# Will this change to a Trainium2 kernel pass its check?

The kernel runs 3 model parts in a row (glmedge, zamba, falcon3) on the 8 cores of one Trainium2 chip. It is written with Tile and Bass and kept as a source tree under src/, which a build step joins into one file. The check builds it, runs it in the instruction-level simulator with the race detector on, and compares the outputs with a reference. The source before the change passes.

## The change

~~~diff
--- a/src/falcon3/keys.py
+++ b/src/falcon3/keys.py
@@ -3,16 +3,15 @@
 from src.falcon3.config import BATCH, CACHE, HEAD
 from src.falcon3.plan import KEYS, KEYS_T
 PAIRS = BATCH // 4
-def load_pair(k, f, half, n):
-    raw = k.arena.tile(KEYS[half], [P, 2, 2 * HEAD], BF16, f"keys{half}", n)
-    first = 2 * (PAIRS * half + n)
-    source = f.cached("k_past", slice(first, first + 2))
-    k.stream.load(raw, *((raw[:, b, :], source[:, b, :]) for b in range(2)))
-    return raw
+def load_half(k, f, half):
+    f.raw_keys[half] = [k.arena.tile(KEYS[half], [P, 2, 2 * HEAD], BF16, f"keys{half}", n) for n in range(PAIRS)]
+    for n, raw in enumerate(f.raw_keys[half]):
+        first = 2 * (PAIRS * half + n)
+        source = f.cached("k_past", slice(first, first + 2))
+        k.stream.load(raw, *((raw[:, b, :], source[:, b, :]) for b in range(2)))
 def turn_keys(k, f, half):
+    raw = f.raw_keys[half]
     f.keys[half] = k.arena.tile(KEYS_T[half], [P, BATCH // 2, 2, CACHE], BF16, f"keys_t{half}")
-    raw = [load_pair(k, f, half, n) for n in range(PAIRS)]
-    yield 20000
     for n in range(PAIRS):
         yield 3000
         bank = k.arena.single("keys_bank", BF16)[:].rearrange("p (n f) -> p n f", n=8)
--- a/src/falcon3/plan.py
+++ b/src/falcon3/plan.py
@@ -15,7 +15,7 @@
 ROWS_T, SENT = Place("temp_a", 7840), Place("temp_a", 3072)
 class Falcon3:
     def __init__(self, k):
-        self.k, self.w, self.keys = k, k.of(NAME), {}
+        self.k, self.w, self.keys, self.raw_keys = k, k.of(NAME), {}, {}
     def tile(self, place, shape, dtype, name):
         return self.k.arena.tile(place, shape, dtype, name)
     def load_vectors(self):
--- a/src/schedule.py
+++ b/src/schedule.py
@@ -20,7 +20,7 @@
         layer.load_vectors()
     k.vectors.load("pair")
     g.load_own()
-def attention_part(k, g, z):
+def attention_part(k, g, z, f):
     loom, attend, due = k.loom, [], k.exchange.due
     def turn_x(i, *on_dve):
         for half in range(2):
@@ -33,7 +33,7 @@
     turn_x(1, False, True)
     loom.weave(qkv.project(k, g, 1), *attend)
     loom.until(lambda: attend[0].done, *attend)
-    k.stream.release(4, behind=k.exchange.last)
+    k.stream.release(12)
     attend.append(Side(attention.attend(k, g, 1, lambda: prologue.squares(k, g, 2))))
     loom.weave(qkv.project(k, g, 2), *attend)
     attend.append(Side(attention.attend(k, g, 2)))
@@ -41,9 +41,11 @@
     loom.reach(due["a", 0], *attend)
     loom.weave(wo.attention_out(k, g, 0), attend[1])
     wo.second_norm(k, g, 0)
+    k.stream.release()
+    loom.until(lambda: attend[1].done and attend[2].done, *attend)
+    keys.load_half(k, f, 0)
     z.load_weights()
-    k.stream.release(behind=k.exchange.last)
-    loom.until(lambda: attend[1].done and attend[2].done, *attend)
+    k.stream.release()
     loom.weave(wo.attention_out(k, g, 1))
     wo.second_norm(k, g, 1)
     def last_tile():
@@ -88,7 +90,8 @@
         yield from end
 def zamba_part(k, g, z, f, sides):
     loom = k.loom
-    turned = Side(keys.turn_keys(k, f, 1))
+    keys.load_half(k, f, 1)
+    turned = Side(keys.turn_keys(k, f, 1), 15000)
     ends, before = [turned], []
     def first_output():
         yield from zamba_finish.finish(k, z, 0, g.x2[0])
@@ -127,7 +130,7 @@
     g, z, f = Glmedge(k), Zamba(k), Falcon3(k)
     with k.tc.manual_schedule(engines=ENGINES):
         loads(k, g, z, f)
-        sides = mlp_part(k, g, z, f, attention_part(k, g, z))
+        sides = mlp_part(k, g, z, f, attention_part(k, g, z, f))
         f.load_weights()
         k.loom.stream.wait = 0
         zamba_part(k, g, z, f, sides)
~~~

## Review

The change moves raw key loads and alters stream releases in src/schedule.py. What does src/schedule.py show of the order of loads, releases and weaves?

~~~text
$ cat -n src/schedule.py | sed -n '1,80p'
1	from concourse import mybir
2	from src.common.tables import LOG_EXP
3	from src.common.weave import Side
4	from src.falcon3 import chain as falcon3_chain, keys, rope as falcon3_rope
5	from src.falcon3.plan import Falcon3
6	from src.glmedge import attention, finish as glmedge_finish, mlp, prologue, qkv, wo
7	from src.glmedge.plan import Glmedge
8	from src.zamba import chain, finish as zamba_finish, inproj, out
9	from src.zamba.plan import Zamba
10	ENGINES = {getattr(mybir.EngineType, name) for name in ("PE", "Activation", "DVE", "Pool", "SP")}
11	MLP = ((0, 0), (1, 0), (2, 0), (0, 1), (1, 1), (2, 1), (0, 2), (1, 2), 0, (2, 2), 1, 2)
12	def loads(k, g, z, f):
13	    k.tables.use(LOG_EXP)
14	    g.load_first()
15	    g.load_rest()
16	    k.stream.release(4)
17	    k.read_rank()
18	    k.read_early_rank()
19	    for layer in (g, z, f):
20	        layer.load_vectors()
21	    k.vectors.load("pair")
22	    g.load_own()
23	def attention_part(k, g, z):
24	    loom, attend, due = k.loom, [], k.exchange.due
25	    def turn_x(i, *on_dve):
26	        for half in range(2):
27	            prologue.turn_x(k, g, i, half, on_dve[half])
28	    turn_x(0, True, False)
29	    prologue.squares(k, g, 0)
30	    loom.weave(qkv.project(k, g, 0))
31	    attend.append(Side(attention.attend(k, g, 0, lambda: prologue.squares(k, g, 1), lambda: turn_x(2, True, True))))
32	    attend[0].pass_time(0)
33	    turn_x(1, False, True)
34	    loom.weave(qkv.project(k, g, 1), *attend)
35	    loom.until(lambda: attend[0].done, *attend)
36	    k.stream.release(4, behind=k.exchange.last)
37	    attend.append(Side(attention.attend(k, g, 1, lambda: prologue.squares(k, g, 2))))
38	    loom.weave(qkv.project(k, g, 2), *attend)
39	    attend.append(Side(attention.attend(k, g, 2)))
40	    k.vectors.take_pairs()
41	    loom.reach(due["a", 0], *attend)
42	    loom.weave(wo.attention_out(k, g, 0), attend[1])
43	    wo.second_norm(k, g, 0)
44	    z.load_weights()
45	    k.stream.release(behind=k.exchange.last)
46	    loom.until(lambda: attend[1].done and attend[2].done, *attend)
47	    loom.weave(wo.attention_out(k, g, 1))
48	    wo.second_norm(k, g, 1)
49	    def last_tile():
50	        yield k.exchange.left(("a", 2))
51	        yield from wo.attention_out(k, g, 2, side=True)
52	        yield 900
53	        wo.second_norm(k, g, 2)
54	    return Side(last_tile())
55	def mlp_part(k, g, z, f, last):
56	    loom = k.loom
57	    def constants():
58	        while not last.done:
59	            yield 500
60	        k.vectors.load("column", "row")
61	        yield 12000
62	        k.vectors.turn()
63	        z.make_constants()
64	        f.make_constants()
65	    def turned(i, third):
66	        yield 1500
67	        mlp.turn_hidden(k, g, i, third)
68	    sides, turns = [last, Side(constants()), Side(keys.turn_keys(k, f, 0), 40000)], {}
69	    for step in MLP:
70	        if isinstance(step, tuple):
71	            loom.weave(mlp.gate_up(k, g, *step), *sides)
72	            turns[step] = Side(turned(*step))
73	            sides.append(turns[step])
74	        else:
75	            loom.until(lambda: turns[step, 2].done, *sides)
76	            loom.weave(mlp.down(k, g, step), *sides)
77	            sides.append(Side(finished(k, g, z, step)))
78	    return sides
79	def finished(k, g, z, i):
80	    end = glmedge_finish.finish(k, g, i)
~~~

Those lines showed the order in attention_part and mlp_part. What places, sizes and offsets does src/falcon3/plan.py set for KEYS and KEYS_T?

~~~text
$ cat -n src/falcon3/plan.py | sed -n '1,70p'
1	from src.common.arena import Place
2	from src.common.stream import Weight
3	from src.common.types import ALU, BF16, P, WIDTH
4	from src.falcon3.config import BATCH, FIRST, HEAD, HEADS, NAME, STEP
5	WQ, WK, WV, WO = Place("gate_up", 0), Place("gate_up", 16384), Place("gate_up", 24576), Place("gate_up", 32768)
6	VALUES, KEYS_T = Place("down", 0), (Place("wo", 0), Place("down", 16384))
7	SEL, SEL_X, BY_ROW = Place("const", 3968), Place("const", 4000), Place("const", 4224)
8	KEYS = Place("temp_b", 0, 2048, 4), Place("temp_a", 0, 2048, 4)
9	BY_COS, BY_SIN, TURNED, V_NEW, PART = (Place("temp_a", at) for at in (0, 1024, 2048, 2560, 0))
10	Q_SPREAD, SCORES, PROBS = Place("temp_a", 4096), Place("temp_a", 4096), Place("temp_a", 5152)
11	X_T, OUT = Place("temp_a", 6144), Place("temp_a", 6144)
12	Q_T, K_NEW, DIAGONAL, P_NEW, MIX_T, FACTOR, STATS, SQUARES, PROBS_T = (
13	    Place("temp_a", at) for at in (7168, 7296, 7360, 7424, 7488, 7616, 7680, 7712, 5696)
14	)
15	ROWS_T, SENT = Place("temp_a", 7840), Place("temp_a", 3072)
16	class Falcon3:
17	    def __init__(self, k):
18	        self.k, self.w, self.keys = k, k.of(NAME), {}
19	    def tile(self, place, shape, dtype, name):
20	        return self.k.arena.tile(place, shape, dtype, name)
21	    def load_vectors(self):
22	        w, v = self.w, self.k.vectors
23	        v.pair("g_a_falcon", w["g_a"])
24	        for name in ("cos", "sin"):
25	            v.spread(name, w[name][0, :])
26	    def make_constants(self):
27	        nc = self.k.nc
28	        self.cos, self.sin = self.k.vectors.on_all("cos"), self.k.vectors.on_all("sin")
29	        nc.vector.memset(self.cos[96:, :], 1.0)
30	        nc.vector.memset(self.sin[96:, :], 0.0)
31	        self.by_row = self.tile(BY_ROW, [P, HEADS, 4, 4], BF16, "by_row")
32	        self.sel, self.sel_x = self.tile(SEL, [P, 4, 4], BF16, "sel"), self.tile(SEL_X, [P, 2, BATCH], BF16, "sel_x")
33	        self._ones(self.by_row, [[-16, HEADS], [-36, 4], [-1, 4]], 0)
34	        self._ones(self.sel, [[-36, 4], [-1, 4]], 0)
35	        self._ones(self.sel, [[-36, 4], [-1, 4]], -16, clear=False)
36	        self._ones(self.sel_x, [[-STEP * BATCH, 2], [-STEP, BATCH]], -FIRST)
37	    def _ones(self, tile, pattern, base, clear=True):
38	        if clear:
39	            self.k.nc.vector.memset(tile[:], 0.0)
40	        self.k.nc.gpsimd.affine_select(
41	            out=tile[:], in_=tile[:], compare_op=ALU.not_equal, fill=1.0, base=base, pattern=pattern, channel_multiplier=1
42	        )
43	    def load_weights(self):
44	        k, w = self.k, self.w
45	        self.wq, self.wk, self.wv = (
46	            Weight(k, at, f"f{name}", WIDTH, n, 2, "pair") for at, name, n in ((WQ, "wq", HEADS * HEAD), (WK, "wk", HEAD), (WV, "wv", HEAD))
47	        )
48	        for weight, name in ((self.wq, "w_q"), (self.wk, "w_k"), (self.wv, "w_v")):
49	            weight.add("falcon3 qkv", w[name])
50	        self.values = []
51	        for first in range(0, BATCH, 4):
52	            tile = self.tile(Place(VALUES.region, VALUES.offset + first * 1024), [P, 4, 2 * HEAD], BF16, f"values{first}")
53	            source = self.cached("v_past", slice(first, first + 4))
54	            k.stream.add("falcon3 values", tile, *((tile[:, b, :], source[:, b, :]) for b in range(4)))
55	            self.values.append(tile)
56	        self.wo = Weight(k, WO, "fwo", HEADS * HEAD, WIDTH, 1)
57	        self.wo.add("falcon3 out", w["w_o"])
58	    def cached(self, name, batches):
59	        return self.w[name][batches].rearrange("b o (p n) e -> p b (o n e)", p=P)
~~~

src/falcon3/plan.py imports Weight from src/common/stream.py. What do load, release, need and add do there with queues and semaphores?

~~~text
$ cat -n src/common/stream.py | sed -n '1,80p'
1	from collections import deque
2	from concourse import mybir
3	from src.common.arena import Place
4	from src.common.types import BF16, P
5	DEPTH, RUN = 16, 512
6	SHORT = 4
7	RATE = 400.0
8	BEHIND = mybir.DependencyInfo(mybir.DependencyClass.Sync, mybir.DependencyReason.DATA)
9	class Stream:
10	    def __init__(self, k):
11	        self.k, self.turn, self.queue, self.rate = k, 0, deque(), RATE
12	        self.ring = [k.tc.alloc_semaphore(f"stream_{n}") for n in range(DEPTH)]
13	        self.short = [k.tc.alloc_semaphore(f"short_{n}") for n in range(SHORT)]
14	        self.mark = None
15	    def load(self, tile, *pieces, run=RUN, ring=None):
16	        ring = ring or self.ring
17	        sem = ring[self.turn % len(ring)]
18	        self.turn += 1
19	        with self.k.tc.tile_critical(name=f"load_{self.turn}", done={(sem, 16 * len(pieces)): [tile]}) as section:
20	            for dst, src in pieces:
21	                self.k.nc.sync.dma_start(dst, src, max_dma_last_dim=run).then_inc(sem, 16)
22	        return section
23	    def add(self, label, tile, *pieces, run=RUN):
24	        self.queue.append((label, tile, pieces, run))
25	    def _next(self, follow=None):
26	        _, tile, pieces, run = self.queue.popleft()
27	        section = self.load(tile, *pieces, run=run, ring=self.short)
28	        if follow:
29	            self.k.tc.add_manual_dep(section, follow, BEHIND, reason="the stream follows PE, or lets a send pass")
30	        return sum(dst.nbytes() for dst, _ in pieces)
31	    def flow(self):
32	        while True:
33	            yield self._next(self.mark) / self.rate if self.queue else 500
34	    def release(self, count=None, behind=None):
35	        for _ in range(count or len(self.queue)):
36	            self._next(behind)
37	            behind = None
38	    def need(self, label):
39	        while any(one[0] == label for one in self.queue):
40	            self._next(self.mark)
41	class Weight:
42	    VIEWS = {"tile": "(n p) c -> p n c", "run": "(p n) c -> p n c", "pair": "(r p j) c -> p r j c"}
43	    def __init__(self, k, place, name, rows, columns, each, order="tile"):
44	        self.k, self.each, self.order, self.tiles = k, each, order, []
45	        for first in range(0, rows // P, each):
46	            at = Place(place.region, place.offset + first * columns * 2)
47	            self.tiles.append(k.arena.tile(at, [P, each, columns], BF16, f"{name}_{first}"))
48	    def loads(self, source):
49	        pairs = self.order == "pair"
50	        view = source.rearrange(self.VIEWS[self.order], p=P, **({"j": 2} if pairs else {}))
51	        step = self.each // 2 if pairs else self.each
52	        for i, tile in enumerate(self.tiles):
53	            to = tile[:].rearrange("p (r j) c -> p r j c", j=2) if pairs else tile[:]
54	            yield tile, (to, view[:, i * step : i * step + step])
55	    def add(self, label, source):
56	        for tile, piece in self.loads(source):
57	            self.k.stream.add(label, tile, piece)
58	    def __getitem__(self, at):
59	        n, columns = at if isinstance(at, tuple) else (at, slice(None))
60	        return self.tiles[n // self.each][:, n % self.each, columns]
61	    def tiles_of(self, first, last):
62	        return self.tiles[first // self.each : -(-last // self.each)]
63	def in_turn(*each):
64	    for loads in zip(*each):
65	        yield from loads
~~~

Place names temp_a and temp_b hold the raw keys. Which lines of src place other tiles in temp_b?

~~~text
$ grep -rnE temp_b src
src/common/arena.py:16:    "temp_b": 23072,
src/zamba/plan.py:8:U, INTER, TAPS_D, SKIP_D = (Place("temp_b", at) for at in (0, 3872, 14592, 19712))
src/zamba/plan.py:9:VAL_T, GATED = Place("temp_b", 4896), Place("temp_b", 4896)
src/zamba/plan.py:10:PUT, GET = Place("temp_b", 5920, 256, TILES), Place("temp_b", 6688)
src/zamba/plan.py:11:VAL_DT, MIX_T, DECAYED = Place("temp_b", 6944), Place("temp_b", 6944), Place("temp_b", 7968, 1024, 2)
src/zamba/plan.py:12:STEPS, FADE, CROSS = Place("temp_b", 10016), Place("temp_b", 10016), Place("temp_b", 12064)
src/zamba/plan.py:13:FACTOR_ROW, DIAGONAL, DECAYS = Place("temp_b", 12832, 512, 2), Place("temp_b", 13856), Place("temp_b", 14368)
src/zamba/plan.py:14:SILU_Z, SMALL, STATS = Place("temp_b", 20736, 1024, 2), Place("temp_b", 22784, 32, 5), Place("temp_b", 14464, 32, 4)
src/glmedge/plan.py:10:STATS, FACTORS = Place("temp_b", 14080, 32, 16), Place("const", 4064, 32, TILES)
src/glmedge/plan.py:11:QK, TURNED_QK, BY_COS, BY_SIN = (Place("temp_b", at) for at in (0, 1536, 2304, 3072))
src/glmedge/plan.py:12:V, K_T, Q_T = Place("temp_b", 3840, 256, TILES), Place("temp_b", 4608), Place("temp_b", 5376, 512, 2)
src/glmedge/plan.py:13:PROBS, PROBS_T, MIXED = Place("temp_b", 6400, 1536, 2), Place("temp_b", 9472, 1536, 2), Place("temp_b", 12544, 512, TILES)
src/falcon3/plan.py:8:KEYS = Place("temp_b", 0, 2048, 4), Place("temp_a", 0, 2048, 4)
~~~

src/common/stream.py shows one turn counter shared by a ring of 16 and a short ring of 4, and behind as a dependency of the first load. Which loads does src/glmedge/plan.py queue, in which order and places?

~~~text
$ cat -n src/glmedge/plan.py | sed -n '1,80p'
1	from concourse import bass
2	from src.common.arena import Place
3	from src.common.stream import Weight
4	from src.common.types import BF16, F32, KT, OWN, P, TILES, WIDTH
5	from src.glmedge.config import HIDDEN, NAME, THIRD
6	WQ, WK, WV = Place("qkv", 0), Place("qkv", 8192), Place("qkv", 12288)
7	WO, GATE_UP, DOWN = Place("wo", 0), Place("gate_up", 0, 2048, 24), Place("down", 0)
8	X, X_OWN = Place("down", 0, 4096, TILES), Place("temp_a", 7680)
9	COS, SIN, GAIN, GAIN_RAW = (Place("const", at) for at in (3456, 3648, 3840, 3904))
10	STATS, FACTORS = Place("temp_b", 14080, 32, 16), Place("const", 4064, 32, TILES)
11	QK, TURNED_QK, BY_COS, BY_SIN = (Place("temp_b", at) for at in (0, 1536, 2304, 3072))
12	V, K_T, Q_T = Place("temp_b", 3840, 256, TILES), Place("temp_b", 4608), Place("temp_b", 5376, 512, 2)
13	PROBS, PROBS_T, MIXED = Place("temp_b", 6400, 1536, 2), Place("temp_b", 9472, 1536, 2), Place("temp_b", 12544, 512, TILES)
14	SILU, HID, HID_T = Place("temp_a", 0, 512, 2), Place("temp_a", 1024, 512, 4), Place("temp_a", 3072, 1536, TILES)
15	class GateUp:
16	    def __init__(self, k):
17	        self.k = k
18	        self.tiles = [k.arena.tile(GATE_UP, [P, 2, 2, THIRD], BF16, "gate_up", n) for n in range(3 * KT // 2)]
19	    def add(self, gate, up):
20	        for n, tile in enumerate(self.tiles):
21	            third, pair = n // (KT // 2), n % (KT // 2)
22	            columns = slice(third * THIRD, third * THIRD + THIRD)
23	            view = lambda source: source[pair * 2 * P : (pair + 1) * 2 * P, columns].rearrange("(p j) c -> p j c", j=2)
24	            self.k.stream.add("gate and up", tile, *((tile[:, :, s, :], view(source)) for s, source in enumerate((gate, up))))
25	    def __getitem__(self, at):
26	        third, n = at
27	        return self.tiles[third * KT // 2 + n // 2][:, n % 2].rearrange("p s c -> p (s c)")
28	    def tiles_of(self, third, first, last):
29	        return self.tiles[(third * KT + first) // 2 : (third * KT + last) // 2]
30	class Glmedge:
31	    def __init__(self, k):
32	        self.k, self.w = k, k.of(NAME)
33	        tile = k.arena.tile
34	        self.x = [tile(X, [P, WIDTH], BF16, "x", i) for i in range(TILES)]
35	        self.x_own = tile(X_OWN, [P, TILES, OWN], BF16, "x_own")
36	        self.wq, self.wk, self.wv = (Weight(k, at, name, WIDTH, n, 8, "run") for at, name, n in ((WQ, "wq", 256), (WK, "wk", P), (WV, "wv", P)))
37	        self.wo = Weight(k, WO, "wo", WIDTH, OWN, 8)
38	        self.gate_up = GateUp(k)
39	        self.down = Weight(k, DOWN, "down", HIDDEN, WIDTH, 1)
40	        self.cos, self.sin = tile(COS, [P, TILES, 32], BF16, "cos"), tile(SIN, [P, TILES, 32], BF16, "sin")
41	        self.k_t = tile(K_T, [P, TILES * P], BF16, "k_t")
42	        self.v, self.x1, self.factor, self.factor_m, self.qk, self.hid, self.hid_t = {}, {}, {}, {}, {}, {}, {}
43	        self.rounded, self.x2 = {}, {}
44	    def stat(self, n, width=1, place=STATS):
45	        return self.k.arena.tile(place, [P, width], F32, "stat", n)
46	    def load_first(self):
47	        k, w = self.k, self.w
48	        load = lambda *args: k.stream.load(*args, run=4096)
49	        load(self.x[0], (self.x[0][:], w["x"][:P, :]))
50	        raw = k.arena.tile(GAIN_RAW, [P, KT], BF16, "gain_raw")
51	        self.gain = k.arena.tile(GAIN, [P, KT], F32, "gain")
52	        load(raw, (raw[:], w["g_a"].rearrange("(p n) -> p n", p=P)))
53	        k.nc.vector.tensor_copy(self.gain[:], raw[:])
54	        for tile, name in ((self.cos, "cos"), (self.sin, "sin")):
55	            load(tile, (tile[:], w[name].rearrange("(i p) c -> p i c", p=P)))
56	        first, second = zip(*(tuple(weight.loads(w[name])) for weight, name in ((self.wq, "w_q"), (self.wk, "w_k"), (self.wv, "w_v"))))
57	        for tile, piece in (*first, *second):
58	            load(tile, piece)
59	        for i in range(1, TILES):
60	            load(self.x[i], (self.x[i][:], w["x"][i * P : i * P + P, :]))
61	    def load_vectors(self):
62	        self.k.vectors.pair("g_m", self.w["g_m"])
63	    def load_own(self):
64	        own = self.w["x"][:, bass.ds(self.k.early_rank * OWN, OWN)].rearrange("(i p) c -> p i c", p=P)
65	        self.k.nc.gpsimd.dma_start(self.x_own[:], own)
66	    def load_rest(self):
67	        k, w = self.k, self.w
68	        for tile, piece in self.wo.loads(w["w_o"]):
69	            k.stream.load(tile, piece)
70	        self.gate_up.add(w["w_gate"], w["w_up"])
71	        self.down.add("down", w["w_down"])
~~~

The load path issues on nc.sync. Which other lines of src issue on nc.sync, use the exchange's last, or add manual dependencies and semaphores?

~~~text
$ grep -rnE 'nc\.sync|\.last\b|add_manual_dep|tile_critical|alloc_semaphore|BEHIND|stream\.(load|add|short|ring|mark)|remote|dma_start' src
src/schedule.py:36:    k.stream.release(4, behind=k.exchange.last)
src/schedule.py:45:    k.stream.release(behind=k.exchange.last)
src/common/stream.py:8:BEHIND = mybir.DependencyInfo(mybir.DependencyClass.Sync, mybir.DependencyReason.DATA)
src/common/stream.py:12:        self.ring = [k.tc.alloc_semaphore(f"stream_{n}") for n in range(DEPTH)]
src/common/stream.py:13:        self.short = [k.tc.alloc_semaphore(f"short_{n}") for n in range(SHORT)]
src/common/stream.py:19:        with self.k.tc.tile_critical(name=f"load_{self.turn}", done={(sem, 16 * len(pieces)): [tile]}) as section:
src/common/stream.py:21:                self.k.nc.sync.dma_start(dst, src, max_dma_last_dim=run).then_inc(sem, 16)
src/common/stream.py:29:            self.k.tc.add_manual_dep(section, follow, BEHIND, reason="the stream follows PE, or lets a send pass")
src/common/stream.py:57:            self.k.stream.add(label, tile, piece)
src/common/root.py:22:            cc.remote_dma(words(of_rank(rank)), words(src), remote_sem=lane, pid=root.pnc, routing_id=root.rid, dma_engine_mask=mask)
src/common/root.py:36:                    self.k.nc.sync.dma_start(out, arrived)
src/common/vectors.py:33:                self.k.nc.gpsimd.dma_start(dst, src)
src/common/exchange.py:16:        self.used, self.loom, self.due, self.last = 0, loom, {}, None
src/common/exchange.py:32:        inc = self.cc.remote_dma_broadcast_einops(words(dst), words(src), remote_sem=lane, **how)
src/common/exchange.py:34:        self.last = self.cc.last_trigger.ins.name
src/common/pipeline.py:4:        self.filled, self.by_act, self.by_dve = (k.tc.alloc_semaphore(f"pipe_{name}") for name in ("filled", "by_act", "by_dve"))
src/common/pipeline.py:8:        with self.k.tc.tile_critical(name=f"pipe_{self.turn}", done=done) as section:
src/common/pipeline.py:15:        self.k.stream.mark = section.name
src/common/kernel.py:26:        self.rank = self.nc.sync.partition_id()
src/zamba/inproj.py:33:        k.stream.mark = nc.tensor.matmul(z.steps[i], k.exchange.operand(i, n), z.wdt[:, n, :], start=n == 0, stop=n == KT - 1).ins.name
src/zamba/inproj.py:36:        k.stream.mark = nc.tensor.matmul(bank[:, :P], z.wbc[:, n, :], k.exchange.operand(i, n), start=n == 0, stop=n == KT - 1).ins.name
src/zamba/inproj.py:45:            k.stream.mark = k.nc.tensor.matmul(to, w, k.exchange.operand(i, n), start=n == 0, stop=n == KT - 1).ins.name
src/zamba/plan.py:67:        k, w, add = self.k, self.w, self.k.stream.add
src/glmedge/plan.py:24:            self.k.stream.add("gate and up", tile, *((tile[:, :, s, :], view(source)) for s, source in enumerate((gate, up))))
src/glmedge/plan.py:48:        load = lambda *args: k.stream.load(*args, run=4096)
src/glmedge/plan.py:65:        self.k.nc.gpsimd.dma_start(self.x_own[:], own)
src/glmedge/plan.py:69:            k.stream.load(tile, piece)
src/glmedge/wo.py:8:        k.stream.mark = nc.tensor.matmul(bank[:, :OWN], mixed, g.wo[n], start=n == 0, stop=n == KT - 1).ins.name
src/glmedge/qkv.py:12:                k.stream.mark = nc.tensor.matmul(bank[:, at], x, w[n], start=first, stop=last, skip_group_check=True).ins.name
src/falcon3/plan.py:54:            k.stream.add("falcon3 values", tile, *((tile[:, b, :], source[:, b, :]) for b in range(4)))
src/falcon3/keys.py:10:    k.stream.load(raw, *((raw[:, b, :], source[:, b, :]) for b in range(2)))
~~~

src/glmedge/plan.py queues gate_up tiles and then down tiles, whose region also holds x. How does src/common/kernel.py set the stream's flow and its wait?

~~~text
$ cat -n src/common/kernel.py | sed -n '1,70p'
1	from src.common.arena import Arena
2	from src.common.consts import Consts
3	from src.common.exchange import Exchange
4	from src.common.pipeline import Pipeline
5	from src.common.root import Root
6	from src.common.stream import Stream
7	from src.common.tables import Tables
8	from src.common.vectors import Vectors
9	from src.common.weave import Loom, Side
10	class Kernel:
11	    def __init__(self, tc, ins, outs, stack):
12	        self.tc, self.nc, self.ins, self.outs = tc, tc.nc, ins, outs
13	        self.arena = Arena(tc, stack)
14	        self.consts = Consts(self.nc, self.arena)
15	        self.loom = Loom()
16	        self.exchange = Exchange(tc, self.arena, stack, self.loom)
17	        self.root = Root(self)
18	        self.tables = Tables(self.nc)
19	        self.stream = Stream(self)
20	        self.pipe = Pipeline(self)
21	        self.loom.stream = Side(self.stream.flow(), 1e9)
22	        self.vectors = Vectors(self)
23	    def read_early_rank(self):
24	        self.early_rank = self.nc.gpsimd.partition_id()
25	    def read_rank(self):
26	        self.rank = self.nc.sync.partition_id()
27	    def of(self, layer):
28	        return {name.removeprefix(layer + "_"): t for name, t in self.ins.items() if name.startswith(layer + "_")}
~~~

Kernel.py sets the stream's wait to 1e9, so the flow likely sends nothing before src/schedule.py resets it. Counting loads puts keys 0 on slots of the ring of 16 (12 initial loads, 2 for wo, then the queue). What do the docs say of a semaphore reused by tile_critical's done map?

~~~text
$ grep -rnE 'done=|done map|`done`|same semaphore|reuse[sd]? .*sem|sem.* reuse|clears? (it|the sem)' docs
(library or docs, not printed)
~~~

Wo.py takes part in the weave after load_half(0), and its weights were loaded on ring slots 12 and 13 by the count. Which tiles and memory does src/glmedge/wo.py read and write after load_half(0)?

~~~text
$ cat -n src/glmedge/wo.py | sed -n '1,60p'
1	from src.common.residual import ROUNDED, X1, send_turned
2	from src.common.types import ALU, BF16, F32, KT, OWN, P
3	def attention_out(k, g, i, side=False):
4	    nc = k.nc
5	    bank = k.arena.wide("wo") if side else k.arena.main(2 - 2 * i, "wo")
6	    for n in range(KT):
7	        mixed = k.exchange.a[i][:, n // 2, n % 2 * P : n % 2 * P + P]
8	        k.stream.mark = nc.tensor.matmul(bank[:, :OWN], mixed, g.wo[n], start=n == 0, stop=n == KT - 1).ins.name
9	        if not side:
10	            yield OWN
11	    rounded = k.arena.tile(ROUNDED, [P, OWN], BF16, "x1_bf16", i)
12	    nc.vector.tensor_tensor(rounded[:], bank[:, :OWN], g.x_own[:, i, :], ALU.add)
13	    g.rounded[i] = rounded
14	    g.x1[i] = k.arena.tile(X1, [P, OWN], F32, "x1", i)
15	    nc.vector.tensor_tensor(g.x1[i][:], bank[:, :OWN], g.x_own[:, i, :], ALU.add)
16	def second_norm(k, g, i):
17	    send_turned(k, i, g.rounded[i], k.vectors.own("g_m"))
~~~

Wo.py reads x_own up to the last tile and takes no temp_b. The docs grep named line 118 and several below it in docs/trainium-docs/programming-models/02-tile.md; what do they say of shared semaphores?

~~~text
$ cat -n docs/trainium-docs/programming-models/02-tile.md | sed -n '116,166p'
(library or docs, not printed)
~~~

For sections with done=, the tile page says that Tile keeps one running count of a listed semaphore to the end of the context and holds back an increment until the section before has reached its count; increments from other cores are excepted. Key loads for half 0 follow attend[2] in emission. Which of the tiles in temp_b does src/glmedge/attention.py use, where does it send from, and where does it yield?

~~~text
$ cat -n src/glmedge/attention.py | sed -n '1,70p'
1	from src.common.softmax import softmax
2	from src.common.transposes import turn
3	from src.common.types import BF16, P
4	from src.glmedge.config import HEADS, SCALE
5	from src.glmedge.plan import MIXED, PROBS, PROBS_T
6	from src.glmedge.rope import rotate, to_dimensions
7	def probabilities(k, g, i, q_t):
8	    nc = k.nc
9	    seen = (i + 1) * P
10	    scores = k.arena.wide("scores")[:].rearrange("p (h s) -> p h s", h=HEADS)
11	    for h in range(HEADS):
12	        nc.tensor.matmul(scores[:, h, :seen], q_t[:, h, :], g.k_t[:, :seen], start=True, stop=False)
13	        nc.tensor.matmul(scores[:, h, i * P : seen], k.consts.ident[:], k.consts.hide[:], start=False, stop=True)
14	    probs = k.arena.tile(PROBS, [P, HEADS, 384], BF16, "probs", i)
15	    softmax(k, probs[:, :, :seen], scores[:, :, :seen], g.stat(4 + i, 4), SCALE)
16	    return probs
17	def attend(k, g, i, on_act=lambda: None, on_dve=lambda: None):
18	    nc = k.nc
19	    turned = rotate(k, g, i)
20	    yield 500
21	    q_t = to_dimensions(k, g, i, turned)
22	    yield 500
23	    probs = probabilities(k, g, i, q_t)
24	    on_act()
25	    yield 2000
26	    bank = k.arena.single("probs_t", BF16)[:].rearrange("p (n f) -> p n f", n=8)
27	    turn(nc, k.consts, bank, [probs[:, h, s * P : s * P + P] for s in range(i + 1) for h in range(HEADS)])
28	    probs_t = k.arena.tile(PROBS_T, [P, 6, P], BF16, "probs_t", i)
29	    nc.vector.tensor_copy(probs_t[:, : 2 * i + 2, :], bank[:, : 2 * i + 2, :])
30	    on_dve()
31	    yield 500
32	    mix = k.arena.single("mix")
33	    for s in range(i + 1):
34	        both = probs_t[:, 2 * s : 2 * s + 2, :].rearrange("p h f -> p (h f)")
35	        nc.tensor.matmul(mix[:, : 2 * P], g.v[s][:], both, start=s == 0, stop=s == i)
36	    mixed = k.arena.tile(MIXED, [P, 2 * P], BF16, "mixed", i)
37	    nc.scalar.copy(mixed[:], mix[:, : 2 * P])
38	    k.exchange.gather(("a", i), k.exchange.a[i][:, :, : 2 * P], mixed[:])
~~~

The key turns now come earlier. Does turn_hidden in src/glmedge/mlp.py take and copy its bank in one step, and what does it read from temp_a?

~~~text
$ cat -n src/glmedge/mlp.py | sed -n '12,62p'
12	    g.factor_m[i] = g.stat(i, place=FACTORS)
13	    rstd_of_parts(k, g.factor_m[i][:], sums(k.exchange.b[i][:]), WIDTH, EPS)
14	def gate_up(k, g, i, third):
15	    nc, pipe, turns = k.nc, k.pipe, len(g.hid)
16	    if third == 0:
17	        factor(k, g, i)
18	    bank = k.arena.next_main("gate_up")
19	    silu = k.arena.tile(SILU, [P, THIRD], BF16, "silu", turns)
20	    hid = g.hid[i, third] = k.arena.tile(HID, [P, THIRD], BF16, "hid", turns)
21	    gate, up = bank[:, :THIRD], bank[:, THIRD:]
22	    def evacuate():
23	        factor = g.factor_m[i]
24	        pipe.act(lambda: nc.scalar.activation(silu[:], gate, ACT.Silu, scale=factor[:]))
25	        pipe.dve(lambda: nc.vector.scalar_tensor_tensor(hid[:], up, factor[:], silu[:], ALU.mult, ALU.mult), after_act=1)
26	        return {(pipe.by_act, 1): [], (pipe.by_dve, 1): [factor, bank, silu, hid]}
27	    for first in range(0, KT, EACH):
28	        products = [
29	            (bank[:], k.exchange.operand(i, n), g.gate_up[third, n], n == 0, n == KT - 1) for n in range(first, first + EACH)
30	        ]
31	        used = [k.exchange.b[i], *g.gate_up.tiles_of(third, first, first + EACH)]
32	        if first + EACH < KT:
33	            pipe.piece(products, used + [bank])
34	        else:
35	            k.tables.use(SILU_SET)
36	            pipe.piece(products, used, evacuate)
37	        yield 2 * THIRD * EACH
38	def turn_hidden(k, g, i, third):
39	    if third == 0:
40	        g.hid_t[i] = k.arena.tile(HID_T, [P, BLOCKS, P], BF16, "hid_t", i)
41	    bank = k.arena.single("hid_t", BF16)[:].rearrange("p (n f) -> p n f", n=8)
42	    turn(k.nc, k.consts, bank, [g.hid[i, third][:, :P], g.hid[i, third][:, P:]])
43	    copy = k.nc.scalar.copy if third % 2 else k.nc.vector.tensor_copy
44	    copy(g.hid_t[i][:, 2 * third : 2 * third + 2, :], bank[:, :2, :])
45	def down(k, g, i):
46	    pipe, hid_t = k.pipe, g.hid_t[i]
47	    partial = k.arena.tile(PARTIAL, [P, CORES, OWN + 2], BF16, "partial", i)
48	    for c in range(4):
49	        bank = k.arena.next_main("down")
50	        out = partial[:, 2 * c : 2 * c + 2, :OWN]
51	        products = [(bank[:], hid_t[:, m, :], g.down[m, slice(512 * c, 512 * c + 512)], m == 0, m == BLOCKS - 1) for m in range(BLOCKS)]
52	        evacuate = lambda: pipe.copy_out(c % 2, out, bank[:].rearrange("p (s c) -> p s c", s=2), [bank, partial])
53	        pipe.piece(products, [hid_t, *g.down.tiles], evacuate)
54	        yield 512 * BLOCKS
55	    k.exchange.scatter(("a", i), k.exchange.a[i][:, :, :OWN], partial[:, :, :OWN])
~~~

In src/glmedge/mlp.py turn_hidden takes, fills and copies its bank in one step, and down reads hid_t.

## Verdict

1. The change loads raw keys earlier, turns them earlier, releases 12 queued loads instead of 4, and drops both manual dependencies on the last send.
2. Queue: 24 gate_up tiles and likely 6 down tiles; 4 and 12 leave 14, so the queue is not empty. kernel.py line 21 waits 1e9, so the flow takes none before src/schedule.py resets it. release(12) reaches gate_up tiles; x in the down region is overwritten after squares(2), issued in attend[1].
3. Half 0 in temp_b 0 to 8192 overlaps QK, V, K_T, Q_T and PROBS. Attention emits their uses before load_half, so Tile orders the DMA. MIXED starts at 12544. The turn now needs 40000 plus 4 times 3000, sooner than before.
4. Half 1 in temp_a 0 to 8192 overlaps SILU, HID, HID_T and x_own. The last mlp.down and wo.py lines 12 and 15 precede it in emission.
5. Semaphores: half 0 moves to likely slots 12 to 15, of which 12 and 13 also carried wo. Tile counts cumulatively and makes an increment wait for the former count, so no wait meets another increment.
6. The removed dependencies on a send likely change only time.
7. The bank of hid_t is filled and copied without a yield. The likely outcome is a pass.

Forecast: passes.

## The check

~~~text
tile_stack_glmedge_zamba_falcon3.py: 48 modules, 1583 lines
Relative error of output 0 in the simulator: 4.297e-03
Relative error of output 1 in the simulator: 6.472e-03
Relative error of output 2 in the simulator: 7.220e-03
1 passed
~~~

## What the pass rests on

The check passed with all three outputs near the reference. The order that weighs most is that attend[2] has issued its last read in temp_b before the early key loads of half 0. Does the check fail when load_half(0) stands before that until?

In src/schedule.py the until on attend[1] and attend[2] guards the early loads of half 0. Its steps read g.v (temp_b 3840 to 4608) and probs copy 0 (6400 to 7936), while the raw keys fill 0 to 8192. With load_half first, attend[2] has likely not issued its steps after the yield of 2000, so its transposes and mix matmuls would be ordered after the key DMAs and read key bytes through the v and probs tiles.

~~~diff
--- a/src/schedule.py
+++ b/src/schedule.py
@@ -42,8 +42,8 @@
     loom.weave(wo.attention_out(k, g, 0), attend[1])
     wo.second_norm(k, g, 0)
     k.stream.release()
+    keys.load_half(k, f, 0)
     loom.until(lambda: attend[1].done and attend[2].done, *attend)
-    keys.load_half(k, f, 0)
     z.load_weights()
     k.stream.release()
     loom.weave(wo.attention_out(k, g, 1))
~~~

Bad read: the run should stop on a read of probs or v of GLM-Edge attention tile 2, potentially conflicting with the raw tiles keys0 that were loaded over them. Likely no deadlock and no race detector message.

~~~text
tile_stack_glmedge_zamba_falcon3.py: 48 modules, 1583 lines
E   concourse.bass_interp.DeadlockException: Deadlock detected!
E   Tile keys0_1_764 (needed by I-4242, InstRemoteWaitInc from src/common/stream.py:19) is waiting for a slot of tag 'offset=191808 bytes=2048 bufs=1 align_bytes=32' of pool 'arena' (bufs=1); live tiles on the bytes of that tag's free slots: v_0_352.
E   If tiles on the same bytes must be live at the same time, give one of them other bytes, for example with offset= or a larger ring window.
Core 0 deadlocked waiting for tile slot keys0_1_764 (space=SB, bytes=262144, tag=Some("offset=191808 bytes=2048 bufs=1 align_bytes=32_arena_95")) in I-4242
(cores stuck: [0]; every core's waits and its program are in check.log)
1 failed
~~~

## Why

In src/schedule.py the changed kernel runs loom.until on attend[1] and attend[2] before keys.load_half(k, f, 0), which places four raw key tiles in temp_b, bytes 0 to 8192. With that order the check passed. With the two lines swapped, Tile's scheduler refused the build: keys0_1 (bytes 2048 to 4096) waited for a slot on whose bytes v_0 (from 3840) was live, and attention.py line 35 reads g.v in the mix. The runs do not isolate the early load of half 1, the new release counts or the two dropped dependencies.

The try's forecast slipped in expecting attention's later reads to run and find key bytes; the build stopped first, on the tile slot.

In these runs, raw keys placed in temp_b after attention's last steps were issued held, and raw keys placed before that until failed.

Read before the verdict: src/schedule.py:1-80, src/falcon3/plan.py:1-70, src/common/stream.py:1-80, src/glmedge/plan.py:1-80, src/common/kernel.py:1-70, src/glmedge/wo.py:1-60, docs/trainium-docs/programming-models/02-tile.md:116-166, src/glmedge/attention.py:1-70, src/glmedge/mlp.py:12-62.
